# Will this change to a Trainium2 kernel pass its check?

The kernel runs 3 model parts in a row (dino, conformer, roberta) on the 8 cores of one Trainium2 chip. It is written with Tile and Bass and kept as a source tree under src/, which a build step joins into one file. The check builds it, runs it in the instruction-level simulator with the race detector on, and compares the outputs with a reference. The source before the change passes.

## The change

~~~diff
--- a/src/dino/attention.py
+++ b/src/dino/attention.py
@@ -10,7 +10,7 @@
 NOWNED = CORES // 2
 V2_FROM = 2
 WO_UNITS = (4, 6, 8, 10, 12, 14, 16, 23, 26, 27, 28, 29)
-TURN_A = (3, 4)
+TURN_A = 3
 def normalize(k, sec, safe, groups, read_all_first):
     nc, ats, at = k.nc, [], 0
     for acc, _, _ in groups:
@@ -104,10 +104,11 @@
                 next(pair_normal)
             if u == n_pair + 1:
                 next(pair_normal, None)
-            if u - n_pair in TURN_A:
+            if u - n_pair == TURN_A:
                 sec.pe.reach(sec.mixed, 4)
-                peer = u - n_pair == TURN_A[1]
-                mixA_job = turn_mix(k, sec, pair_mix, P, peer, k.mixA, k.bias_qkv[:, BIAS_V01 : BIAS_V01 + 1])
+                bias = k.bias_qkv[:, BIAS_V01 : BIAS_V01 + 1]
+                for peer in (False, True):
+                    mixA_job = turn_mix(k, sec, pair_mix, P, peer, k.mixA, bias, k.acc_ps[:, 1, :] if peer else None)
         use_unit(k, sec, len(units) - 1, units[-1])
         assert next(todo, "over") == "over"
         sec.pe.reach(sec.read, 4)
~~~

## Review

The change moves the peer turn_mix call from unit n_pair+4 to n_pair+3, where the own one already runs, and hands k.acc_ps[:, 1, :] to the second one. What does turn_mix in src/dino/attention.py do with the bank it is given?

~~~text
$ cat -n src/dino/attention.py | sed -n '1,75p'
1	import concourse.bass as bass
2	from src.common.base import ALU, BF16, CORES, P
3	from src.common.evacuate import copy
4	from src.common.softmax import divide
5	from src.dino.config import BIAS_V01, BIAS_V2, CHUNKS, E, NT, TE, TH, TL, VW, chunk_at
6	from src.dino.guard import exact_attention
7	from src.dino.plan import score_tiles
8	from src.dino.scores import HEAD2_BANKS, exp_unit, head2_units, pair_units, score_unit, use_unit
9	from src.dino.side_jobs import Section, jobs, scale_wo
10	NOWNED = CORES // 2
11	V2_FROM = 2
12	WO_UNITS = (4, 6, 8, 10, 12, 14, 16, 23, 26, 27, 28, 29)
13	TURN_A = (3, 4)
14	def normalize(k, sec, safe, groups, read_all_first):
15	    nc, ats, at = k.nc, [], 0
16	    for acc, _, _ in groups:
17	        nc.vector.reciprocal(k.inv[:, at : at + acc.shape[1]], acc[:, :, E])
18	        ats.append(at)
19	        at += acc.shape[1]
20	    nc.vector.drain()
21	    def read(at, acc, mix):
22	        sec.read.mark(divide(nc, mix, acc[:, :, 0:E], k.inv[:, at : at + acc.shape[1]], safe))
23	    def add(mix, exact):
24	        sec.mixed.mark(nc.vector.tensor_tensor(out=mix, in0=mix, in1=exact, op=ALU.add))
25	    if read_all_first:
26	        for at, (acc, mix, _) in zip(ats, groups):
27	            read(at, acc, mix)
28	        yield
29	        nc.vector.drain()
30	        for _, mix, exact in groups:
31	            add(mix, exact)
32	        return
33	    for at, (acc, mix, exact) in zip(ats, groups):
34	        read(at, acc, mix)
35	        nc.vector.drain()
36	        add(mix, exact)
37	        yield
38	def turn_mix(k, sec, src, m, peer, dst, bias, own_bank=None):
39	    nc = k.nc
40	    blocks = dst[:].rearrange("q (b two t) -> q b two t", two=2, t=TL)
41	    turned = (k.side_ps[:] if own_bank is None else own_bank).bitcast(BF16)
42	    side = k.peer_side if peer else k.own_side
43	    def matmuls():
44	        for c, (first, n) in enumerate(CHUNKS):
45	            at = chunk_at(c, peer)
46	            i, rows = at.start // P, slice(at.start % P, at.start % P + n)
47	            k.pe.transpose(turned[0:m, first : first + n], src(i)[rows], rows)
48	        return k.pe.last
49	    def store():
50	        out = blocks[:, :, bass.ds(side, 1), :].rearrange("q b o t -> q (b o) t")
51	        for at, tokens in ((0, P), (TH - E, TE)):
52	            part = slice(0, P) if tokens == P else slice(P, TL)
53	            source = turned[0:m, at : at + NOWNED * tokens].rearrange("q (b t) -> q b t", t=tokens)
54	            last = nc.vector.tensor_scalar_add(out[:, :, part], source, bias)
55	        return last
56	    return sec.side.run(matmuls, store, own_bank is not None)
57	def acc_group(k, bank, c, n, mix, exact):
58	    src = k.acc_ps[:, bank, c * VW : (c + n) * VW].rearrange("p (i c) -> p i c", c=VW)
59	    return src, mix, k.mix_exact[:, exact : exact + n, :]
60	def pair_groups(k):
61	    groups = []
62	    for a, n in ((0, 6), (12, 6), (6, 3), (9, 3)):
63	        h, i = divmod(a, NT)
64	        groups.append(acc_group(k, a // 6, a % 6, n, k.mix[:, i : i + n, h, :], a))
65	    return groups
66	def head2_groups(k):
67	    parts = ((0, 5), (5, NT - 5))
68	    return [acc_group(k, b, 0, n, k.mix[:, i : i + n, 2, :], 2 * NT + i) for b, (i, n) in zip(HEAD2_BANKS, parts)]
69	def attention(k):
70	    score_tiles(k)
71	    exact_attention(k)
72	    section(k)
73	    k.exchange.all_to_all("mixA", k.gotA[:], k.mixA[:], "R p (S t) -> S p R t")
74	    k.exchange.all_to_all("mixB", k.gotB[0:E], k.mixB[:], "R p (S t) -> S p R t")
75	    k.got_all = copy(k.nc, False, k.gotB[E:P, 0::2, :], k.gotB[0:E, 1::2, :])
~~~

The loop with TURN_A lies further down in src/dino/attention.py. Which units, waits and closing counts surround the loop in the rest of the file?

~~~text
$ cat -n src/dino/attention.py | sed -n '76,145p'
76	def section(k):
77	    sec, done = Section(k), {}
78	    pair, head2 = pair_units(k), head2_units(k)
79	    units, n_pair = pair + head2, len(pair)
80	    pair_mix = lambda i: k.mix[:, i, 0:2, :].rearrange("p h e -> p (h e)")
81	    head_mix = lambda i: k.mix[:, i, 2, :]
82	    with k.tc.tile_critical(name="attention", done=done):
83	        todo = jobs(k, sec)
84	        score_unit(k, sec, 0, units[0])
85	        score_unit(k, sec, 1, units[1])
86	        next(todo)
87	        for u, unit in enumerate(units):
88	            exp_unit(k, sec, u, unit)
89	            sec.pe.reach(sec.exps, u + 1)
90	            if u + 2 < len(units):
91	                score_unit(k, sec, u + 2, units[u + 2])
92	            if u % 2 or u >= n_pair - V2_FROM:
93	                next(todo, None)
94	            if u in WO_UNITS:
95	                sec.scaled.mark(scale_wo(k, WO_UNITS.index(u)))
96	            if u < n_pair:
97	                use_unit(k, sec, u, unit)
98	            elif u > n_pair:
99	                sec.pe.reach(sec.read, 2)
100	                use_unit(k, sec, u - 1, units[u - 1])
101	            if u == n_pair - 1:
102	                sec.dve.reach(sec.used, n_pair)
103	                pair_normal = normalize(k, sec, k.safe[:, 3:4], pair_groups(k), True)
104	                next(pair_normal)
105	            if u == n_pair + 1:
106	                next(pair_normal, None)
107	            if u - n_pair in TURN_A:
108	                sec.pe.reach(sec.mixed, 4)
109	                peer = u - n_pair == TURN_A[1]
110	                mixA_job = turn_mix(k, sec, pair_mix, P, peer, k.mixA, k.bias_qkv[:, BIAS_V01 : BIAS_V01 + 1])
111	        use_unit(k, sec, len(units) - 1, units[-1])
112	        assert next(todo, "over") == "over"
113	        sec.pe.reach(sec.read, 4)
114	        k.pe.warm(5, k.acc_ps[:, 1, :])
115	        sec.dve.reach(sec.used, len(units))
116	        for _ in normalize(k, sec, k.safe[:, 2:3], head2_groups(k), False):
117	            pass
118	        bias = k.bias_qkv[0:E, BIAS_V2 : BIAS_V2 + 1]
119	        for peer in (False, True):
120	            sec.pe.reach(sec.mixed, 5 + peer)
121	            turn_mix(k, sec, head_mix, E, peer, k.mixB, bias, k.acc_ps[:, 1, :] if peer else None)
122	        nu = len(units)
123	        def finished(count, n, *tiles):
124	            done.setdefault((count.sem, n), []).extend(t[:] for t in tiles)
125	        vectors = k.vectors
126	        finished(sec.exps, nu, *k.score_ps, *k.exp_ring, k.scale)
127	        finished(sec.scores, n_pair, k.q01, k.k01)
128	        finished(sec.scores, nu, k.qk2, k.kq2)
129	        finished(sec.used, nu, k.v)
130	        finished(sec.filled, sec.last_v, k.w_qkv, k.h, k.weight("own_x").whole(), vectors.rows)
131	        finished(sec.filled, sec.side.n, k.consts.zeros)
132	        finished(sec.stored, sec.last_v, vectors.cols, k.bo_ls, k.x2)
133	        finished(sec.stored, mixA_job, k.mixA)
134	        finished(sec.stored, sec.side.n, k.mixB, k.mix, k.side_ps, k.acc_ps, k.consts.ident, k.bias_qkv)
135	        finished(sec.read, sec.read.n)
136	        finished(sec.scaled, sec.scaled.n, *(t for n in ("w_o_a", "w_o_b", "ls_a") for t in k.weight(n).tiles))
137	        finished(sec.mixed, sec.mixed.n, k.inv, k.mix_exact, k.safe)
~~~

score_unit, exp_unit, use_unit and HEAD2_BANKS come from src/dino/scores.py. Which bank of k.acc_ps does each accumulator use, and at which units is bank 1 written?

~~~text
$ cat -n src/dino/scores.py | sed -n '1,80p'
1	from src.common.base import P
2	from src.common.softmax import exp_rows
3	from src.dino.config import E, NT, VW
4	from src.dino.plan import RING, UB
5	NB = NT * NT
6	HEAD2_BANKS = (0, 2)
7	def block_runs(b0, b1):
8	    runs, b = [], b0
9	    while b < b1:
10	        j, i = divmod(b, NT)
11	        n = min(b1 - b, NT - i)
12	        runs.append((j, i * P, n * P, (b - b0) * P))
13	        b += n
14	    return runs
15	class Unit:
16	    def __init__(self, streams, heads, acc, fresh):
17	        self.streams, self.heads, self.acc, self.fresh = streams, heads, acc, fresh
18	def pair_units(k):
19	    acc_ap = lambda a: k.acc_ps[:, a // 6, (a % 6) * VW : (a % 6 + 1) * VW]
20	    acc = lambda half, i: ((half * NT + i) // 6, acc_ap(half * NT + i))
21	    fresh = {0, 1, 2}
22	    return [Unit([(k.k01, k.q01, b, min(b + UB, NB))] * 2, (0, 1), acc, fresh) for b in range(0, NB, UB)]
23	def head2_units(k):
24	    bank = lambda i: HEAD2_BANKS[i // 5]
25	    acc = lambda half, i: (bank(i), k.acc_ps[:, bank(i), (i % 5) * VW : (i % 5 + 1) * VW])
26	    n, fresh, units = (NB + 1) // 2, set(HEAD2_BANKS), []
27	    for b in range(0, n, UB):
28	        streams = [(k.kq2, k.qk2, b, min(b + UB, n))]
29	        if n + b < NB:
30	            streams.append((k.qk2, k.kq2, n + b, min(n + b + UB, NB)))
31	        units.append(Unit(streams, (2, 2), acc, fresh))
32	    return units
33	def score_unit(k, sec, u, unit):
34	    s = k.score_ps[u % 2]
35	    sec.pe.reach(sec.exps, u - 1)
36	    todo = [block_runs(b0, b1) for _, _, b0, b1 in unit.streams]
37	    for r in range(max(map(len, todo))):
38	        for half, runs in enumerate(todo):
39	            if r < len(runs):
40	                keys, queries, _, _ = unit.streams[half]
41	                rows = slice(half * E, (half + 1) * E)
42	                j, q0, n, off = runs[r]
43	                k.pe.mm(s[:, half, off : off + n], keys[rows, j * P : (j + 1) * P], queries[rows, q0 : q0 + n], True, True)
44	    sec.scores.mark(k.pe.last)
45	def exp_unit(k, sec, u, unit):
46	    s, e = k.score_ps[u % 2], k.exp_ring[u % RING]
47	    sec.act.reach(sec.scores, u + 1)
48	    sec.act.reach(sec.used, u + 1 - RING)
49	    n = [(b1 - b0) * P for _, _, b0, b1 in unit.streams]
50	    if n[0] == n[-1] and len(n) == 2:
51	        out, in_ = e[:, :, 0 : n[0]], s[:, :, 0 : n[0]]
52	    else:
53	        assert len(n) == 1
54	        out, in_ = e[:, 0, 0 : n[0]], s[:, 0, 0 : n[0]]
55	    scale = k.scale[:, 1:2] if unit.heads[0] < 2 else k.scale[:, 0:1]
56	    sec.exps.mark(exp_rows(k.nc, out, in_, scale=scale))
57	def use_unit(k, sec, u, unit):
58	    e = k.exp_ring[u % RING]
59	    sec.pe.reach(sec.exps, u + 1)
60	    for half, (_, _, b0, b1) in enumerate(unit.streams):
61	        for b in range(b0, b1):
62	            (j, i), h = divmod(b, NT), unit.heads[half]
63	            sec.pe.reach(sec.stored, sec.v_job[j, h])
64	            bank, out = unit.acc(half, i)
65	            block = e[:, half, (b - b0) * P : (b - b0 + 1) * P]
66	            k.pe.mm(out, block, k.v[:, j, h, :], bank in unit.fresh, j == NT - 1, skip_group_check=True)
67	            unit.fresh.discard(bank)
68	    sec.used.mark(k.pe.last)
~~~

Bank 1 of k.acc_ps holds pair accumulators 6 to 11, and HEAD2_BANKS is (0, 2). Section and jobs come from src/dino/side_jobs.py. How do the side jobs share the side bank?

~~~text
$ cat -n src/dino/side_jobs.py | sed -n '1,80p'
1	from src.common.base import ALU, BF16, P, spread_inner
2	from src.common.evacuate import copy
3	from src.common.order import SideJobs, Waits
4	from src.dino.config import COL_V, E, G, H, KT, NC, NT, TG, V_FIRST
5	from src.dino.params import vec
6	from src.dino.plan import output_weight
7	V2_LATE = (5, 6, 7, 8)
8	class Section:
9	    def __init__(self, k):
10	        count = k.m.counters.count
11	        self.scores = count("scores")
12	        self.exps = count("exps")
13	        self.used = count("used")
14	        self.filled = count("filled")
15	        self.stored = count("stored")
16	        self.read = count("read")
17	        self.mixed = count("mixed")
18	        self.scaled = count("scaled")
19	        self.pe, self.act, self.dve = (Waits(e) for e in (k.nc.tensor, k.nc.scalar, k.nc.vector))
20	        self.side = SideJobs(self.pe, self.dve, self.filled, self.stored)
21	        self.v_job = {(t, h): 0 for t in range(V_FIRST) for h in range(H)}
22	def project_v(k, sec, t, h0, n):
23	    bank, cols = k.side_ps, slice(COL_V + h0 * E, COL_V + (h0 + n) * E)
24	    last_c = NC - 1
25	    if t < last_c:
26	        parts = [(slice(0, P), k.h_own[t])]
27	    elif t > last_c:
28	        parts = [(slice(0, P), k.h_peer[t - NC])]
29	    else:
30	        parts = [(slice(0, E), k.h_own[last_c]), (slice(E, P), k.h_peer[last_c])]
31	    def matmuls():
32	        for j in range(KT):
33	            for rows, h in parts:
34	                k.pe.mm(bank[rows, 0 : n * E], h[:, j, :], k.w_qkv[:, j, cols], j == 0, j == KT - 1)
35	        return k.pe.last
36	    out = k.v[:, t, h0 : h0 + n, 0:E]
37	    store = lambda: copy(k.nc, False, out, bank[:, 0 : n * E].rearrange("p (h e) -> p h e", e=E))
38	    job = sec.side.run(matmuls, store)
39	    sec.v_job.update({(t, h): job for h in range(h0, h0 + n)})
40	def turn_vectors(k, sec):
41	    bank = k.side_ps[:].bitcast(BF16).unsqueeze(1)
42	    sec.side.run(lambda: k.vectors.turn(k.pe, bank), lambda: k.vectors.store(k.nc, bank))
43	def turn_own_x(k, sec):
44	    nc, own_x = k.nc, k.weight("own_x").whole()
45	    for g in range(G):
46	        turned = k.side_ps[:].bitcast(BF16)[:, 0 : KT * TG].rearrange("p (m t) -> p m t", t=TG)
47	        rows = lambda m: own_x[:, g, m * P : (m + 1) * P]
48	        def store():
49	            if g == 0:
50	                nc.vector.drain()
51	                nc.vector.tensor_mul(k.bo_ls[:], vec(k, "b_o", 0, KT), vec(k, "ls_a", 0, KT))
52	                nc.vector.drain()
53	            out = k.x2[:, :, g * TG : (g + 1) * TG]
54	            return nc.vector.tensor_tensor(out=out, in0=turned, in1=spread_inner(k.bo_ls[:], TG), op=ALU.add)
55	        sec.side.run(lambda: k.pe.transpose_tiles(lambda m: turned[:, m, :], rows, range(KT)), store)
56	        yield
57	def scale_wo(k, s):
58	    w = output_weight(k, s)
59	    return k.nc.vector.tensor_tensor(out=w, in0=w, in1=k.weight("ls_a").at(0), op=ALU.mult)
60	def jobs(k, sec):
61	    for t in range(V_FIRST, NT):
62	        project_v(k, sec, t, 0, 2 if t in V2_LATE else H)
63	        yield
64	    turn_vectors(k, sec)
65	    yield
66	    yield from turn_own_x(k, sec)
67	    for t in V2_LATE:
68	        project_v(k, sec, t, 2, 1)
69	        yield
70	    sec.last_v = sec.side.n
~~~

The chunks and token ranges of turn_mix come from CHUNKS, chunk_at, TL, TH and TE, and the jobs count with NT, V_FIRST and G. What are the values in src/dino/config.py?

~~~text
$ grep -rnE . src/dino/config.py
1:from src.common.base import CORES, P, TOKENS
2:from src.common.machine import Layer
3:T = 1152
4:NT = T // P
5:D = 1536
6:KT = D // P
7:H = 3
8:E = 64
9:HD = H * E
10:VW = E + 2
11:F = 4096
12:TH = T // 2
13:TL = T // CORES
14:G = 2
15:TG = TL // G
16:TE = TL - P
17:FH = F // 2
18:FT = FH // P
19:FC = 512
20:NFC = FH // FC
21:FPC = FC // P
22:DR = 4
23:NDR = FT // DR
24:SPLIT = 8
25:EPS = 1e-6
26:SCALE = 0.125
27:COL_Q01, COL_QK2, COL_K01, COL_V = 0, P, 2 * P, 3 * P
28:BIAS_Q01, BIAS_K01, BIAS_QK2, BIAS_V01, BIAS_V2 = range(5)
29:CHUNKS = ((0, P), (P, P), (2 * P, P), (3 * P, P), (4 * P, E))
30:NC = len(CHUNKS)
31:V_FIRST = 3
32:OUT_CHUNKS = ((0, 4), (4, 2), (6, 2), (8, 4))
33:ONWARD_CHUNKS = 3
34:PART_TILES = 2
35:class Dino(Layer):
36:    name = "dino"
37:def chunk_at(c, peer):
38:    first, n = CHUNKS[c]
39:    if peer:
40:        first = TH if c == NC - 1 else TH + E + first
(60 lines in all)
~~~

src/dino/scores.py imports RING and UB from src/dino/plan.py. What are the banks of k.acc_ps and k.side_ps, and where are k.mixA, RING and UB set there?

~~~text
$ cat -n src/dino/plan.py | sed -n '1,80p'
1	import concourse.bass as bass
2	from src.common.arena import Banks, Span
3	from src.common.base import BF16, CORES, F32, P
4	from src.common.exchange import Block
5	from src.common.stream import Weight, row_pieces
6	from src.dino.config import (
7	    D, DR, E, FC, FT, G, H, HD, KT, NC, NDR, NFC, NT, ONWARD_CHUNKS, OUT_CHUNKS, PART_TILES, T, TE, TG, TL, VW,
8	    chunk_row,
9	)
10	STAGES = ("ln1", "attention", "oproj", "ln2", "gate_up", "down", "hand_over")
11	AREAS = {
12	    "dino.keep": Span(2048, 8192, "ln1", "hand_over"),
13	    "dino.early": Span(10240, 49152, "ln1", "ln2"),
14	    "dino.last_w": Span(10240, 12288, "gate_up", "hand_over"),
15	    "dino.att": Span(59392, 75104, "ln1", "attention"),
16	    "dino.ln1": Span(134496, 29120, "ln1", "ln1"),
17	    "dino.exps": Span(134496, 12288, "attention", "attention"),
18	    "dino.exact": Span(146784, 16832, "attention", "attention"),
19	    "dino.squares": Span(163616, 6912, "ln1", "ln1"),
20	    "dino.x2": Span(163616, 6912, "attention", "gate_up"),
21	    "dino.exact_more": Span(170528, 5440, "attention", "attention"),
22	    "dino.late": Span(59392, 32768, "oproj", "hand_over"),
23	    "dino.late_w": Span(104960, 49152, "oproj", "gate_up"),
24	    "dino.ln2": Span(154112, 8960, "oproj", "gate_up"),
25	    "dino.rows": Span(154112, 4096, "down", "hand_over"),
26	    "dino.w_o": Span(175968, 36864, "ln1", "oproj"),
27	    "dino.down_w": Span(175968, 36864, "ln2", "hand_over"),
28	}
29	W_SLOT = KT * FC * 2
30	MLP_BANKS = {f"b{i}": Banks(i) for i in range(8)}
31	BANKS = {
32	    "ln1": {
33	        **{f"turned{i}": Banks(i) for i in range(2)},
34	        **{name: Banks(2 + 2 * i, places=2) for i, name in enumerate(("q01", "k01", "qk2"))},
35	    },
36	    "attention": {"score0": Banks(0, 2), "score1": Banks(2, 2), "acc": Banks(4, 3), "side": Banks(7)},
37	    **dict.fromkeys(("oproj", "ln2", "gate_up"), MLP_BANKS),
38	    "down": {"down": Banks(2, places=5), "turned": Banks(0, places=2)},
39	    "hand_over": {
40	        "turned": Banks(0, places=2), "late": Banks(2, places=2), "one": Banks(4, places=2), "own_up": Banks(6, 2),
41	    },
42	}
43	RING = 6
44	UB = 4
45	FIRST_BLOCK = Block(*(f"chunk{c}" for c in range(NC)), "mixA", "mixB")
46	SECOND_BLOCK = Block(
47	    *(f"h2_{g}" for g in range(G)), *(f"part{i}" for i in range(KT // PART_TILES)), "part_sent", "rows", "rows_sent",
48	)
49	def keep_tiles(k):
50	    area = k.area("keep")
51	    k.gotA = area.tile([P, 8, TL], BF16, name="gotA")
52	    k.gotB = area.tile([P, 8, TL], BF16, name="gotB")
53	    k.bias_qkv = area.tile([P, 5], F32, name="bias_qkv")
54	def attention_tiles(k):
55	    area = k.area("att")
56	    k.h = area.tile([P, NT, KT, P], BF16, name="h")
57	    half = k.h[:, NC - 1, :, :].rearrange("p (two j) n -> p two (j n)", two=2)
58	    half = [half[:, i, :].rearrange("p (j n) -> p j n", n=E) for i in range(2)]
59	    k.h_own = [k.h[:, c, :, :] for c in range(NC - 1)] + [half[0]]
60	    k.h_peer = [k.h[:, NC + c, :, :] for c in range(NC - 1)] + [half[1]]
61	    k.exchange.open(FIRST_BLOCK, [k.h, k.gotA, k.gotB])
62	    k.w_qkv = area.tile([P, KT, 3 * HD], BF16, name="w_qkv")
63	    k.q01, k.k01, k.qk2, k.kq2 = (area.tile([P, T], BF16, name=n) for n in ("q01", "k01", "qk2", "kq2"))
64	    k.v = area.tile([P, NT, H, VW], BF16, name="v")
65	    k.mix = area.tile([P, NT, H, E], BF16, name="mix")
66	    k.mixA = area.tile([P, T], BF16, name="mixA")
67	    k.mixB = area.tile([E, T], BF16, name="mixB")
68	    k.inv = area.tile([P, 2 * NT], F32, name="inv")
69	    k.mix_exact = area.tile([P, H * NT, E], BF16, name="mix_exact")
70	    k.nc.gpsimd.memset(k.mix_exact[:], 0.0)
71	    k.nc.gpsimd.memset(k.v[:, :, :, E:VW], 1.0)
72	    area = k.area("ln1")
73	    k.xt = [area.tile([P, D], BF16, name=f"xt{c}") for c in range(NC)]
74	    k.ln1_row = area.tile([1, 2, D], BF16, name="ln1_row")
75	    k.bias_row = area.tile([1, 3, HD], BF16, name="bias_row")
76	def score_tiles(k):
77	    k.exp_ring = [k.area("exps").tile([P, 2, UB * P], BF16, name=f"exp{i}") for i in range(RING)]
78	    k.score_ps = [k.bank(f"score{i}", [P, 2, 512]) for i in range(2)]
79	    k.acc_ps, k.side_ps = k.bank("acc", [P, 3, 512]), k.bank("side")
80	    k.x2 = k.area("x2").tile([P, KT, TL], F32, name="x2")
~~~

The transposes of turn_mix go through k.pe.transpose and the matmuls through k.pe.mm; line 114 of src/dino/attention.py calls k.pe.warm. Where are transpose, mm and warm of that object defined in src/common?

~~~text
$ grep -rnE 'def (transpose|mm|warm|transpose_tiles|turn|reach|mark|count|divide|exp_rows|copy)\b' src/common
src/common/sums.py:13:    def mm(self, i, k, last=False):
src/common/evacuate.py:2:def copy(nc, on_act, out, in_):
src/common/turn.py:18:    def turn(self, ks, bank):
src/common/turn.py:25:    def copy(self, first, on_act, out):
src/common/norm.py:6:    def count(self, x):
src/common/order.py:24:    def count(self, name):
src/common/order.py:29:    def mark(self, inst):
src/common/order.py:36:    def reach(self, count, n):
src/common/vectors.py:22:    def turn(self, pe, bank):
src/common/pe.py:6:    def mm(self, out, lhsT, rhs, start, stop, **how):
src/common/pe.py:13:    def transpose(self, out, in_, rows=None):
src/common/pe.py:17:    def transpose_tiles(self, out_of, in_of, ks, rows=None):
src/common/pe.py:21:    def warm(self, n, acc):
src/common/softmax.py:4:def exp_rows(nc, out, scores, shift=None, scale=1.0, total=None):
src/common/softmax.py:7:def divide(nc, out, acc, inv, safe=None):
~~~

sec.side.run receives own_bank is not None as a third argument, and src/dino/side_jobs.py imports SideJobs and Waits from src/common/order.py. Which job counts does SideJobs.run wait for with and without its third argument?

~~~text
$ cat -n src/common/order.py | sed -n '33,50p'
33	class Waits:
34	    def __init__(self, engine):
35	        self.engine, self.seen = engine, {}
36	    def reach(self, count, n):
37	        if n > self.seen.get(count, 0):
38	            self.engine.wait_ge(count.sem, n)
39	            self.seen[count] = n
40	class SideJobs:
41	    def __init__(self, pe, dve, filled, stored):
42	        self.pe, self.dve, self.filled, self.stored, self.n = pe, dve, filled, stored, 0
43	    def run(self, matmuls, store, own_bank=False):
44	        if not own_bank:
45	            self.pe.reach(self.stored, self.n)
46	        self.filled.mark(matmuls())
47	        self.n += 1
48	        self.dve.reach(self.filled, self.n)
49	        self.stored.mark(store())
50	        return self.n
~~~

SideJobs.run skips PE's wait on stored when own_bank is given, so the new peer turn in bank 1 has no wait for stored of its own, and mixed 4 is reached before both turns; line 114 of src/dino/attention.py then warms bank 1. The grep placed mm, transpose and warm in src/common/pe.py. What do transpose and warm write?

~~~text
$ cat -n src/common/pe.py | sed -n '1,40p'
1	from src.common.base import P
2	class Pe:
3	    def __init__(self, nc, consts):
4	        self.nc, self.consts = nc, consts
5	        self.last = None
6	    def mm(self, out, lhsT, rhs, start, stop, **how):
7	        self.last = self.nc.tensor.matmul(out, lhsT=lhsT, rhs=rhs, start=start, stop=stop, **how)
8	        return self.last
9	    def sum(self, out, lhsT_of, rhs_of, ks, start=True, stop=True, **how):
10	        for k in ks:
11	            self.mm(out, lhsT_of(k), rhs_of(k), start and k == ks[0], stop and k == ks[-1], **how)
12	        return self.last
13	    def transpose(self, out, in_, rows=None):
14	        rows = rows or slice(0, in_.shape[0])
15	        self.last = self.nc.tensor.transpose(out, in_, self.consts.ident[rows, rows])
16	        return self.last
17	    def transpose_tiles(self, out_of, in_of, ks, rows=None):
18	        for k in ks:
19	            self.transpose(out_of(k), in_of(k), rows)
20	        return self.last
21	    def warm(self, n, acc):
22	        zeros = self.consts.zeros
23	        for _ in range(n):
24	            self.mm(acc, zeros[:, 0:P], zeros[:], True, True)
25	        return self.last
~~~

PE's reach lines in src/dino/attention.py and src/dino/scores.py from the peer turn at unit n_pair+3 to line 114 name exps, read 2, read 4 and v_job counts. What do the documentation pages say of the race detector with PSUM, tile_critical and accesses that no semaphore orders?

~~~text
$ grep -rnE 'race detect|race condition|data race|RaceCondition|detect_race|\braces\b' docs
(library or docs, not printed)
~~~

No side job starts between unit n_pair+3 and line 114, since the 13 yields of jobs end by unit 21; the grep pointed to docs/trainium-docs/memories/02-psum.md lines 189 and 206. Does the detector's PSUM rule exempt a read followed by an unguarded PE write?

~~~text
$ cat -n docs/trainium-docs/memories/02-psum.md | sed -n '176,225p'
(library or docs, not printed)
~~~

The psum page says that accesses of two engines to one bank and the same 32-partition quadrant are reported if nothing orders them. The earlier grep named docs/trainium-docs/programming-models/02-tile.md: what does it say of waits inside tile_critical?

~~~text
$ grep -rnE '[Cc]ritical' docs/trainium-docs/programming-models/02-tile.md
(library or docs, not printed)
~~~

The Tile page says that no waits are added between instructions inside a tile_critical body, so the reach calls and the explicit drains read above are the ordering there. The mixed, stored and filled hazards are closed by lines read, and PE's warm after the peer store in bank 1 has no wait for that store's mark. Does the check report that pair?

## Verdict

1. Altered: at u = n_pair+3 both mixA turns run; the peer turn uses bank 1 of k.acc_ps instead of k.side_ps.
2. Bank 1 before the turn: pair accumulators 6 to 11 lie there (scores.py 19-20), head 2 uses banks 0 and 2 (line 6), and mixed 4 (attention.py 108) follows all four pair reads. Closed.
3. Side bank: job 14 waits for stored 13 (order.py 45); job 15 skips that wait but writes another bank. DVE waits for filled 15 before the store. Closed.
4. Counts and queues: PE marks filled and DVE marks stored in program order, and mixA_job stays 15. The jobs generator has 6+1+2+4 = 13 jobs, the last at u = 21. mixed 4 comes from adds issued at u = 22. Closed.
5. Warm: after the loop, line 114 writes bank 1. Its old guard, read 4, covers the pair reads issued at u = 20, not job 15's store. PE's other reach calls from the turns up to there name exps (ACT, which itself waits only for PE's scores and used), read 2 and v_job values of at most 13. stored 15 is first awaited at job 16, line 121, after warm. Tile adds no waits between the instructions of the critical body.
6. This weighs most: DVE's read of bank 1 and PE's overwrite are unordered. The data are likely still right in time, but the detector reports such a bank pair.

Forecast: data race.

## The check

~~~text
tile_stack_dino_conformer_roberta.py: 50 modules, 3584 lines
E   concourse.bass_interp.WorkerRaceCondition: Worker process crashed during simulation: 1 (exit code 1), 2 (exit code 1), 3 (exit code 1), 4 (exit code 1), 5 (exit code 1), 6 (exit code 1), 7 (exit code 1), 8 (exit code 1)
E   Worker 1 raised bass_rust.PsumBankConflict: PSUM bank conflict (core 0): PE WRITE(acc_2459) and the earlier DVE READ(acc_2459) both use PSUM bank 5, partitions 0-31, and nothing orders them: the earlier instruction is DVE instruction #125 and engine PE is only synchronized with DVE instructions through #120. Two engines may not access one 2048-byte PSUM bank within the same 32-partition quadrant at the same time, reads included and whether or not their bytes overlap (here partitions 0-127 on DVE and 0-127 on PE): the bank is one single-ported RAM per partition and the hardware does not arbitrate. On trn2 the NEFF runs to completion and NRT reports TRAINIUM_NC_ERROR_TYPE_PSUM_COLLISION (NRT_EXEC_COMPLETED_WITH_ERR, code 1004), a colliding read can return corrupted data and a colliding Activation or DVE write is mostly dropped; measured for every pairing of a PE write, an Activation read or write and a DVE read or write in one block, clean across quadrants and across banks. Order the two with a semaphore wait, or put them on different banks. (neuron-cc's scheduler fences such pairs
E   Prior Instruction I-3147 : DVE TensorScalarPtr out=[dt.bfloat16@mixA_120_set:R[DVE_tmp_52657][[1152, 128], [288, 4], [1, 16]]] in=[dt.bfloat16@acc_2459_set+1536:[[3072, 128], [1, 64]], dt.float32@bias_qkv_107_set+3:[[5, 128], [1, 1]]] op0=AluOpType.add reverse0=False op1=AluOpType.bypass reverse1=False apply_transpose=False is_tensor_scalar_addr=False is_scalar_tensor_tensor=False is_tensor_tensor_scan=False negate_second_output=False  update:S[stored]++1 layer=timed_kernel
E   Current Instruction I-3249 :  PE Matmult wait:S[read]>=4 out=[dt.float32@acc_2459_set+512:[[1536, 128], [1, 512]]] in=[dt.bfloat16@zeros_102_set:[[512, 128], [1, 512]], dt.bfloat16@zeros_102_set:[[512, 128], [1, 128]]] start_tensor_calc=True stop_tensor_calc=True tile_size=(128, 128) tile_position=(0, 0)  layer=timed_kernel
E   Prior READ AP: PhysicalAccessPattern(ap=[[3072, 128], [1, 64]], offset=1536, dtype=dt.bfloat16, dynamic_ap_info=None, memref='acc_2459', memsetref='acc_2459_set', shape_register=None, bass_ap=None)
E   Current WRITE AP: PhysicalAccessPattern(ap=[[1536, 128], [1, 512]], offset=512, dtype=dt.float32, dynamic_ap_info=None, memref='acc_2459', memsetref='acc_2459_set', shape_register=None, bass_ap=None)
E   Prior Instruction Traceback:
E     File "test_sim_stack_dino_conformer_roberta.py", line 1161, in test_tile_stack_dino_conformer_roberta
E       _rtest()
E     File "test_sim_stack_dino_conformer_roberta.py", line 867, in test_tile_stack_dino_conformer_roberta
E       _ret = tile_stack_dino_conformer_roberta_kernel(tc, ins, outs)
E     File "src/main.py:10, in tile_stack_dino_conformer_roberta_kernel
E       schedule__run(tc, {layer: of(layer) for layer in SPECS}, outs)
E     File "src/schedule.py:37, in schedule__run
E       schedule__all_stages(m, d, c, r)
E     File "src/schedule.py:43, in schedule__all_stages
E       dino_attention__attention(d)
E     File "src/dino/attention.py:72, in dino_attention__attention
E       dino_attention__section(k)
E     File "src/dino/attention.py:111, in dino_attention__section
E       mixA_job = dino_attention__turn_mix(k, sec, pair_mix, common_base__P, peer, k.mixA, bias, k.acc_ps[:, 1, :] if peer else None)
E     File "src/dino/attention.py:56, in dino_attention__turn_mix
E       return sec.side.run(matmuls, store, own_bank is not None)
E     File "src/common/order.py:49, in run
E       self.stored.mark(store())
E     File "src/dino/attention.py:54, in store
E       last = nc.vector.tensor_scalar_add(out[:, :, part], source, bias)
E   Current Instruction Traceback:
E     File "test_sim_stack_dino_conformer_roberta.py", line 1161, in test_tile_stack_dino_conformer_roberta
E       _rtest()
E     File "test_sim_stack_dino_conformer_roberta.py", line 867, in test_tile_stack_dino_conformer_roberta
E       _ret = tile_stack_dino_conformer_roberta_kernel(tc, ins, outs)
E     File "src/main.py:10, in tile_stack_dino_conformer_roberta_kernel
E       schedule__run(tc, {layer: of(layer) for layer in SPECS}, outs)
E     File "src/schedule.py:37, in schedule__run
E       schedule__all_stages(m, d, c, r)
E     File "src/schedule.py:43, in schedule__all_stages
E       dino_attention__attention(d)
E     File "src/dino/attention.py:72, in dino_attention__attention
E       dino_attention__section(k)
...
E       self.mm(acc, zeros[:, 0:common_base__P], zeros[:], True, True)
E     File "src/common/pe.py:7, in mm
E       self.last = self.nc.tensor.matmul(out, lhsT=lhsT, rhs=rhs, start=start, stop=stop, **how)
E   (The other workers' errors are in this exception's `raised`, and on stderr.)
1 failed
~~~

## Finding the cause

The check did report the pair: PE's Matmult in PSUM bank 5 waits only for read 4, while DVE's TensorScalarPtr there is the mixA store. One open point was whether the bank is also touched later: line 121's peer turn follows job 16's wait for stored 15. Does a wait for stored up to mixA_job before warm order the pair?

The message names a PE write into bank 5 of PSUM, k.acc_ps[:, 1, :], after a DVE read of it that nothing orders. The read is the store of the peer mixA turn, line 54 of src/dino/attention.py; the write is warm, src/common/pe.py line 24. The change set this off by passing k.acc_ps[:, 1, :] to that turn. PE then fills bank 1 at unit n_pair+3, DVE reads it after filled 15 and marks stored 15. PE goes on through the remaining units, where its reach calls name exps, read 2 and stored up to 13, and comes to warm, whose read 4 was marked at unit n_pair-1, before that store. PE waits for stored 15 first at job 16, which follows warm.

~~~diff
--- a/src/dino/attention.py
+++ b/src/dino/attention.py
@@ -112,6 +112,7 @@
         use_unit(k, sec, len(units) - 1, units[-1])
         assert next(todo, "over") == "over"
         sec.pe.reach(sec.read, 4)
+        sec.pe.reach(sec.stored, mixA_job)
         k.pe.warm(5, k.acc_ps[:, 1, :])
         sec.dve.reach(sec.used, len(units))
         for _ in normalize(k, sec, k.safe[:, 2:3], head2_groups(k), False):
~~~

The check should pass. PE waits for stored 15, marked by DVE's last mixA store, before warm writes bank 1. No cycle arises, since that store waits for filled 15, which PE marked at unit n_pair+3. Job 16 asks for the same count and adds no wait.

~~~text
tile_stack_dino_conformer_roberta.py: 50 modules, 3585 lines
Relative error of output 0 in the simulator: 3.047e-03
Relative error of output 1 in the simulator: 4.761e-03
Relative error of output 2 in the simulator: 7.100e-03
1 passed
~~~

## Why

In src/dino/attention.py the change lets the peer mixA turn use `k.acc_ps[:, 1, :]`. DVE's store in `turn_mix` then reads that bank and marks `stored` 15. Later PE's `warm` at old line 114 writes the same bank, behind a wait for `read` 4, which the pair normalization marked at unit n_pair-1, before that store. PE's first wait for `stored` 15 comes in job 16, after `warm`. The check raised `PsumBankConflict` on this pair, and adding `sec.pe.reach(sec.stored, mixA_job)` before `warm` as the only edit made it pass. In these runs, PE's `warm` on bank 1 held where PE had waited for a count that DVE marks at or after its last earlier read of that bank, and failed where every DVE count PE had waited for was marked before that read.

Read before the verdict: src/dino/attention.py:1-75, src/dino/attention.py:76-145, src/dino/scores.py:1-80, src/dino/side_jobs.py:1-80, src/dino/plan.py:1-80, src/common/order.py:33-50, src/common/pe.py:1-40, docs/trainium-docs/memories/02-psum.md:176-225.
